# Will this change to a Trainium2 kernel pass its check?

The kernel runs 3 model parts in a row (granite350, mixerl, yuan) on the 8 cores of one Trainium2 chip. It is written with Tile and Bass and kept as a source tree under src/, which a build step joins into one file. The check builds it, runs it in the instruction-level simulator with the race detector on, and compares the outputs with a reference. The source before the change passes.

## The change

~~~diff
--- a/src/common/arena.py
+++ b/src/common/arena.py
@@ -2,7 +2,7 @@
 from src.common.isa import BANK, BF, F32, P
 CONSTS = {
     "ident": ((128,), BF), "mask": ((128,), BF), "mask_t": ((2, 128), BF), "ones": ((128,), F32), "neg": ((128,), F32),
-    "onesb": ((128,), BF), "negb": ((128,), BF), "half": ((8,), F32), "rows": ((128,), BF), "cols": ((36,), F32),
+    "onesb": ((128,), BF), "negb": ((128,), BF), "half": ((8,), F32), "rows": ((128,), BF), "cols": ((60,), F32),
 }
 GRANITE_W = {"g_wo": ((8, 128), BF), "g_wgu": ((8, 512), BF), "g_wd": ((2, 1024), BF)}
 MIXER_W = {"m_wtu": ((3, 512), BF), "m_wtd": ((4, 384), BF), "m_wup": ((8, 512), BF), "m_wdn": ((4, 1024), BF), "m_vec": ((5, 128), BF)}
@@ -17,7 +17,7 @@
     "g_nm": ((2,), BF), "g_p": ((8, 2, 128), BF), "g_rs": ((2,), F32), "g_mixn": ((128,), BF),
 }
 GRANITE_FFN = {
-    "g_xs": ((8, 128), BF), "g_mix": ((8, 128), BF), "g_mixg": ((3, 8, 128), BF), "g_x1n": ((8, 128), F32), "g_x1b": ((128,), BF),
+    "g_xs": ((8, 128), BF), "g_mix": ((8, 128), BF), "g_mixg": ((3, 8, 128), BF), "g_x1n": ((8, 128), F32), "g_x1b": ((2, 128), BF),
     "g_junk1": ((8, 128), BF), "g_x1": ((8, 65), F32), "g_x1g": ((3, 8, 65), F32), "g_hr": ((8,), F32), "g_cc": ((8,), F32),
     "g_th": ((256,), F32), "g_tmp": ((256,), F32), "g_hid": ((256,), BF), "g_hidt": ((2, 128), BF),
 }
--- a/src/common/columns.py
+++ b/src/common/columns.py
@@ -1,13 +1,15 @@
 from src.common.isa import BF
-ROWS = {"g_a": 0, "g_m": 8, "b_tu": 9, "b_td": 13, "b_up": 16, "y_g": 20}
-COUNT = 36
-def turn(k, bank, at):
+ROWS = {"g_a": 0, "g_m": 32, "b_tu": 33, "b_td": 37, "b_up": 40, "y_g": 44}
+GROUPS = [(0, 8), (32, 60)]
+COUNT = 60
+def turn(k, g, bank, at):
     nc, m = k.nc, k.t
     pe, act, dve, pool = at
-    turned = bank[:].bitcast(BF)[:, 0:COUNT]
-    nc.tensor.transpose(turned, m.rows[0:COUNT, :], m.ident[0:COUNT, 0:COUNT]).then_inc(k.pe, 1)
+    a, b = GROUPS[g]
+    turned = bank[:].bitcast(BF)[:, 0 : b - a]
+    nc.tensor.transpose(turned, m.rows[a:b, :], m.ident[a:b, a:b]).then_inc(k.pe, 1)
     nc.vector.wait_ge(k.pe, pe + 1)
-    nc.vector.tensor_copy(m.cols[:], turned).then_inc(k.dve, 1)
+    nc.vector.tensor_copy(m.cols[:, a:b], turned).then_inc(k.dve, 1)
     return pe + 1, act, dve + 1, pool
 def col(k, name, i=0):
     return k.t.cols[:, ROWS[name] + i : ROWS[name] + i + 1]
--- a/src/common/parts.py
+++ b/src/common/parts.py
@@ -1,6 +1,7 @@
 from src.common import exchange, pe as group
 from src.common.isa import P
 SLOTS, PIECES = 3, 15
+GRANITE, MIXER, YUAN = (0, 1, 2, 3, 4, 8, 9, 10), (5, 6, 7), (11, 12, 13, 14)
 def spread(k, q, at, banks, left):
     nc, s = k.nc, q % SLOTS
     pe, act, dve, pool = at
--- a/src/granite350/ffn.py
+++ b/src/granite350/ffn.py
@@ -44,7 +44,7 @@
     for half, b in enumerate(banks):
         nc.tensor.wait_ge(*left["bank", b])
         group.product(nc, k.banks[b][:], [(m.g_hidt[:, j], m.g_wd[:, j, half * 512 : half * 512 + 512]) for j in range(2)]).then_inc(k.pe, 1)
-    at = parts.spread(k, t, (pe + 2, act, dve, pool), banks, left)
+    at = parts.spread(k, parts.GRANITE[t], (pe + 2, act, dve, pool), banks, left)
     if t + SLOTS < TILES:
         nc.gpsimd.wait_ge(*left["x1 read", t])
         exchange.credit(k, k.x1_ok[s])
--- a/src/granite350/finish.py
+++ b/src/granite350/finish.py
@@ -4,13 +4,13 @@
 from src.granite350.config import RESIDUAL
 def add(k, t, at, left):
     nc, m = k.nc, k.t
-    pe, act, dve, pool = parts.collect(k, t, at, GATE[0], left)
+    pe, act, dve, pool = parts.collect(k, parts.GRANITE[t], at, GATE[0], left)
     nc.vector.wait_ge(k.pe, pe)
     nc.vector.scalar_tensor_tensor(out=m.g_y[:, t], in0=k.banks[GATE[0]][:, 0:P], scalar=RESIDUAL, in1=m.g_x1n[:, t], op0=A.mult, op1=A.add).then_inc(k.dve, 1)
     left["y0", t] = left["bank", GATE[0]] = (k.dve, dve + 1)
     nc.gpsimd.wait_ge(k.dve, dve + 1)
     to, slot, landed = (m.g_yall0, t, k.y0_in[0]) if t < 3 else (m.g_yall1, t - 3, k.y0_in[1])
     exchange.gather(k, to[:, slot], m.g_y[:, t], landed)
-    parts.release(k, t, left)
+    parts.release(k, parts.GRANITE[t], left)
     return pe, act, dve + 1, pool
 
--- a/src/granite350/output.py
+++ b/src/granite350/output.py
@@ -25,7 +25,7 @@
     nc.vector.wait_ge(k.pe, pe + 1)
     nc.vector.scalar_tensor_tensor(out=m.g_x1n[:, t], in0=b, scalar=RESIDUAL, in1=m.g_xs[:, t], op0=A.mult, op1=A.add).then_inc(k.dve, 1)
     nc.vector.wait_ge(k.dve, dve + 1)
-    nc.vector.tensor_copy(m.g_x1b[:], m.g_x1n[:, t]).then_inc(k.dve, 1)
+    nc.vector.tensor_copy(m.g_x1b[:, t % 2], m.g_x1n[:, t]).then_inc(k.dve, 1)
     nc.scalar.wait_ge(k.dve, dve + 1)
     stat = m.g_x1[:, t, 64:65]
     nc.scalar.activation(out=m.g_junk1[:, t], in_=m.g_x1n[:, t], func=F.Square, scale=2.0**-4, accum_out=stat).then_inc(k.act, 1)
@@ -38,7 +38,8 @@
     b = k.banks[GATE[1]][:].bitcast(BF)[:, 0:P]
     nc.tensor.wait_ge(*left["x1", t])
     nc.tensor.wait_ge(*left["bank", GATE[1]])
-    group.turn(nc, b, [m.g_x1b[:]], m.ident).then_inc(k.pe, 1)
+    group.turn(nc, b, [m.g_x1b[:, t % 2]], m.ident).then_inc(k.pe, 1)
+    nc.scalar.wait_ge(*left["columns"])
     nc.scalar.wait_ge(k.pe, pe + 1)
     nc.scalar.activation(out=m.g_x1[:, t, 0:64].bitcast(BF), in_=b, func=F.Copy, scale=columns.col(k, "g_m")).then_inc(k.act, 1)
     left["bank", GATE[1]] = (k.act, act + 1)
--- a/src/granite350/plan.py
+++ b/src/granite350/plan.py
@@ -7,8 +7,9 @@
     "granite350_w_gate": (None, ALL), "granite350_w_up": (None, ALL), "granite350_w_down": (ALL, None), "granite350_g_m": (ALL,),
 }
 FIRST = 0
-LOAD = {"xs": 1, "rows": 2, "wqkv": 3, "rows of others": 7, "cs": 9, "wo": 15, "wgu": 18, "wd": 22}
+LOAD = {"xs": 1, "rows": 2, "wqkv": 3, "cs": 9, "wo": 15, "wgu": 18, "wd": 22}
 X = [0, 6, 8, 16, 17, 20, 21, 23]
+ROWS_OF_OTHERS = [7, 11, 12, 13, 14]
 STATS = [(0, 3), (3, 8)]
 COUNT = 24
 def loads(k):
--- a/src/granite350/prepare.py
+++ b/src/granite350/prepare.py
@@ -2,14 +2,14 @@
 from src.common.arena import PEAKS
 from src.common.isa import A
 from src.common.stream import RING
-from src.granite350.plan import LOAD
+from src.granite350.plan import LOAD, ROWS_OF_OTHERS
 def fold(k, at, left):
     nc, m = k.nc, k.t
     nc.tensor.wait_ge(*left["ident"])
-    for n in (2, 7, 11, 12, 13, 14):
-        nc.tensor.wait_ge(k.ring[n % RING], 16 * (n // RING + 1))
-    pe, act, dve, pool = columns.turn(k, k.banks[PEAKS], at)
-    left["columns"] = left["bank", PEAKS] = (k.dve, dve)
+    n = LOAD["rows"]
+    nc.tensor.wait_ge(k.ring[n % RING], 16 * (n // RING + 1))
+    pe, act, dve, pool = columns.turn(k, 0, k.banks[PEAKS], at)
+    left["bank", PEAKS] = (k.dve, dve)
     for n in range(LOAD["wqkv"], LOAD["wqkv"] + 3):
         nc.vector.wait_ge(k.ring[n % RING], 16 * (n // RING + 1))
     nc.vector.wait_ge(k.dve, dve)
@@ -17,4 +17,12 @@
         nc.vector.tensor_scalar(out=m.g_wqkv[:, c], in0=m.g_wqkv[:, c], scalar1=columns.col(k, "g_a", c), scalar2=None, op0=A.mult).then_inc(k.dve, 1)
     left["w_qkv"] = (k.dve, dve + 8)
     return pe, act, dve + 8, pool
+def others(k, at, left):
+    nc = k.nc
+    for n in ROWS_OF_OTHERS:
+        nc.tensor.wait_ge(k.ring[n % RING], 16 * (n // RING + 1))
+    nc.tensor.wait_ge(*left["bank", PEAKS])
+    at = columns.turn(k, 1, k.banks[PEAKS], at)
+    left["columns"] = left["bank", PEAKS] = (k.dve, at[2])
+    return at
 
--- a/src/mixerl/channels.py
+++ b/src/mixerl/channels.py
@@ -2,7 +2,7 @@
 from src.common.arena import HIDDEN, MIXED_UP
 from src.common.isa import A, BF, F, P
 from src.common.stream import RING
-from src.mixerl.config import FIRST_PIECE, TILES
+from src.mixerl.config import TILES
 from src.mixerl.plan import LOAD
 def hand_out(k, at, left):
     nc, m = k.nc, k.t
@@ -54,5 +54,5 @@
                 nc.tensor.wait_ge(*left["hid", j])
             mm = nc.tensor.matmul(k.banks[b][:], lhsT=m.m_hid[:, j, i * P : i * P + P], rhs=m.m_wdn[:, j, half * 512 : half * 512 + 512], start=j == 0, stop=j == 3)
         mm.then_inc(k.pe, 1)
-    return parts.spread(k, FIRST_PIECE + i, (pe + 2, act, dve, pool), banks, left)
+    return parts.spread(k, parts.MIXER[i], (pe + 2, act, dve, pool), banks, left)
 
--- a/src/mixerl/config.py
+++ b/src/mixerl/config.py
@@ -1,4 +1,3 @@
 TOKENS, TILES = 384, 3
 EPS = 1e-6
-FIRST_PIECE = 8
 
--- a/src/mixerl/finish.py
+++ b/src/mixerl/finish.py
@@ -1,11 +1,10 @@
 from src.common import exchange, parts, pe as group
 from src.common.arena import HIDDEN, MIXED_UP
 from src.common.isa import A, BF, F, P
-from src.mixerl.config import FIRST_PIECE
 def add(k, i, at, left):
     nc, m = k.nc, k.t
     bank = MIXED_UP[i % 2]
-    pe, act, dve, pool = parts.collect(k, FIRST_PIECE + i, at, bank, left)
+    pe, act, dve, pool = parts.collect(k, parts.MIXER[i], at, bank, left)
     nc.vector.wait_ge(*left["x2 + b"])
     nc.vector.wait_ge(k.pe, pe)
     nc.vector.tensor_tensor(out=m.m_y[:, i], in0=k.banks[bank][:, 0:P], in1=m.m_x2[:, i], op=A.add).then_inc(k.dve, 1)
@@ -14,7 +13,7 @@
 def send(k, i, at, left):
     k.nc.gpsimd.wait_ge(*left["y1", i])
     exchange.gather(k, k.t.m_yall[:, i], k.t.m_y[:, i], k.y1_in)
-    parts.release(k, FIRST_PIECE + i, left)
+    parts.release(k, parts.MIXER[i], left)
     return at
 def hand_over(k, i, at, left):
     nc, m = k.nc, k.t
--- /dev/null
+++ b/src/order.py
@@ -0,0 +1,23 @@
+ORDER = [
+    ("consts",), ("turn", 0), ("prepare",), ("squares", 0), ("scales", 0), ("turn", 1), ("project", 0), ("others",), ("squares", 1), ("project", 1),
+    ("split", 0), ("peak", 0, 0), ("split", 1), ("turn", 2), ("scales", 1), ("row", 0), ("turn", 3), ("peak", 1, 0), ("project", 2), ("weights", 0),
+    ("norm", 0), ("row", 1), ("split", 2), ("project", 3), ("mix", 0), ("peak", 2, 0), ("send", 0), ("weights", 1), ("norm", 1), ("split", 3),
+    ("peak", 2, 1), ("turn", 4), ("mix", 1), ("turn", 5), ("send", 1), ("row", 2), ("resid", 0), ("project", 4), ("rturn", 0), ("peak", 3, 0),
+    ("weights", 2), ("norm", 2), ("peak", 3, 1), ("resid", 1), ("project", 5), ("row", 3), ("rturn", 1), ("mix", 2), ("split", 4), ("gate", 0),
+    ("turn", 6), ("peak", 4, 0), ("weights", 3), ("peak", 4, 1), ("norm", 3), ("hturn", 0), ("send", 2), ("split", 5), ("peak", 4, 2), ("resid", 2),
+    ("down", 0), ("peak", 4, 3), ("rturn", 2), ("mix", 3), ("row", 4), ("gate", 1), ("peak", 5, 0), ("fold", 0), ("project", 6), ("hturn", 1),
+    ("peak", 5, 1), ("weights", 4), ("split", 6), ("norm", 4), ("peak", 5, 2), ("down", 1), ("peak", 5, 3), ("mix", 4), ("turn", 7), ("row", 5),
+    ("gate", 2), ("peak", 6, 0), ("project", 7), ("fold", 1), ("send", 3), ("hturn", 2), ("peak", 6, 1), ("send", 4), ("weights", 5), ("add", 1),
+    ("peak", 6, 2), ("down", 2), ("peak", 6, 3), ("split", 7), ("row", 6), ("norm", 5), ("add", 0), ("peak", 7, 0), ("resid", 3), ("mix", 5),
+    ("peak", 7, 1), ("resid", 4), ("rturn", 3), ("peak", 7, 2), ("mstat", 0, 1), ("add", 2), ("peak", 7, 3), ("mstat", 0, 0), ("mstat", 0, 2),
+    ("send", 5), ("weights", 6), ("row", 7), ("norm", 6), ("gate", 3), ("mcenter", 0), ("mix", 6), ("mscale", 0), ("weights", 7), ("send", 6),
+    ("rturn", 4), ("hturn", 3), ("mup",), ("norm", 7), ("mix", 7), ("resid", 5), ("down", 3), ("mdn", 0), ("mdn", 1), ("mstat", 1, 0), ("mdn", 2),
+    ("send", 7), ("mstat", 1, 1), ("mstat", 1, 2), ("gate", 4), ("hturn", 4), ("mcenter", 1), ("add", 3), ("mscale", 1), ("rturn", 5), ("resid", 6),
+    ("mout",), ("resid", 7), ("down", 4), ("gate", 5), ("rturn", 6), ("hturn", 5), ("fold", 2), ("rturn", 7), ("add", 4), ("fold", 3), ("fold", 4),
+    ("mcup", 2), ("mcup", 3), ("fold", 5), ("mcup", 0), ("mcup", 1), ("mcdn", 0), ("mcdn", 1), ("gate", 6), ("mbias",), ("madd", 0), ("fold", 6),
+    ("msend", 0), ("down", 5), ("madd", 1), ("mhand", 0), ("hturn", 6), ("mcdn", 2), ("msend", 1), ("down", 6), ("mhand", 1), ("gate", 7),
+    ("hturn", 7), ("madd", 2), ("msend", 2), ("down", 7), ("add", 6), ("add", 5), ("fold", 7), ("add", 7), ("yscale", 0), ("ygate", 0, 0),
+    ("ygate", 0, 1), ("yhid", 0, 0), ("yhid", 0, 1), ("yscale", 1), ("ygate", 1, 1), ("yturn", 0), ("ygate", 1, 0), ("yhid", 1, 1), ("yhid", 1, 0),
+    ("ydn", 0, 0), ("yturn", 1), ("ydn", 0, 1), ("ydn", 1, 0), ("yadd", 0, 0), ("ydn", 1, 1), ("yadd", 0, 1), ("yadd", 1, 0), ("yadd", 1, 1),
+]
+
--- a/src/schedule.py
+++ b/src/schedule.py
@@ -1,9 +1,10 @@
-from src.common import consts, exchange, stream
+from src import order
+from src.common import consts, stream
 from src.granite350 import attend, ffn, finish as granite_finish, front, output, plan as granite_plan, prepare, scales
 from src.mixerl import channels, finish as mixer_finish, norm, plan as mixer_plan, tokens
 from src.yuan import down, fold, gate, plan as yuan_plan
 STEPS = {
-    "consts": consts.emit, "prepare": prepare.fold, "squares": scales.squares, "scales": scales.scales, "turn": front.turn, "project": front.project, "split": front.split,
+    "consts": consts.emit, "prepare": prepare.fold, "others": prepare.others, "squares": scales.squares, "scales": scales.scales, "turn": front.turn, "project": front.project, "split": front.split,
     "peak": attend.peak, "row": attend.row, "weights": attend.weights, "norm": attend.norm, "mix": attend.mix, "send": output.send_mix,
     "resid": output.residual, "rturn": output.turn, "gate": ffn.gate, "hturn": ffn.turn, "down": ffn.down, "add": granite_finish.add,
     "mstat": norm.stats, "mcenter": norm.center, "mscale": norm.scale, "mup": tokens.up, "mdn": tokens.down,
@@ -11,28 +12,6 @@
     "mhand": mixer_finish.hand_over, "msend": mixer_finish.send,
     "fold": fold.fold, "yscale": gate.scales, "ygate": gate.gate, "yhid": gate.hidden, "yturn": gate.turn, "ydn": down.down, "yadd": down.add,
 }
-def front_of(t):
-    return [("project", t), ("split", t), *[("peak", t, j) for j in range(len(attend.jobs(t)))], ("row", t), ("weights", t), ("norm", t), ("mix", t), ("send", t)]
-ORDER = [("consts",), ("squares", 0), ("turn", 0), ("prepare",), ("squares", 1), ("scales", 0), ("turn", 1), ("scales", 1)]
-for _t in range(8):
-    ORDER += [*front_of(_t), ("fold", _t)]
-    if _t < 6:
-        ORDER += [("turn", _t + 2)]
-    if _t > 1:
-        ORDER += [("resid", _t - 2), ("rturn", _t - 2)]
-    if _t > 3:
-        ORDER += [("gate", _t - 4), ("hturn", _t - 4), ("down", _t - 4)]
-    if _t > 4:
-        ORDER += [("add", _t - 5)]
-ORDER += [("mstat", 0, 0), ("mstat", 0, 1), ("mstat", 0, 2), ("mcenter", 0), ("mscale", 0), ("mup",), ("mdn", 0), ("mdn", 1), ("mdn", 2)]
-ORDER += [("mstat", 1, 0), ("mstat", 1, 1), ("mstat", 1, 2), ("mcenter", 1), ("mscale", 1), ("mout",), ("mbias",)]
-ORDER += [("resid", 6), ("rturn", 6), ("gate", 4), ("hturn", 4), ("down", 4), ("mcup", 0), ("resid", 7), ("rturn", 7), ("add", 3)]
-for _t in range(5, 8):
-    ORDER += [("gate", _t), ("hturn", _t), ("down", _t), ("mcup", _t - 4), ("add", _t - 1)]
-ORDER += [("add", 7), ("mcdn", 0), ("mcdn", 1), ("mcdn", 2)]
-ORDER += [("madd", 0), ("mhand", 0), ("madd", 1), ("mhand", 1), ("msend", 0), ("msend", 1), ("madd", 2), ("msend", 2)]
-ORDER += [("yscale", 0), ("yscale", 1), ("ygate", 0, 0), ("yhid", 0, 0), ("ygate", 0, 1), ("yhid", 0, 1), ("ygate", 1, 0), ("yhid", 1, 0), ("yturn", 0)]
-ORDER += [("ygate", 1, 1), ("yhid", 1, 1), ("ydn", 0, 0), ("ydn", 0, 1), ("yturn", 1), ("yadd", 0, 0), ("ydn", 1, 0), ("yadd", 0, 1), ("ydn", 1, 1), ("yadd", 1, 0), ("yadd", 1, 1)]
 def run(k):
     stream.issue(k, granite_plan.loads(k), granite_plan.FIRST)
     stream.issue(k, mixer_plan.loads(k), mixer_plan.FIRST)
@@ -40,7 +19,7 @@
     left["yuan loads"] = yuan_plan.loads(k)
     stream.issue(k, left["yuan loads"][0:8], yuan_plan.FIRST)
     at = (0, 0, 0, 0)
-    for what, *args in ORDER:
+    for what, *args in order.ORDER:
         at = STEPS[what](k, *args, at, left)
     return at
 
--- a/src/yuan/config.py
+++ b/src/yuan/config.py
@@ -2,5 +2,4 @@
 EPS = 1e-6
 HIDDEN = 688
 BLOCKS = [(j * 128, min(128, 688 - j * 128)) for j in range(6)]
-FIRST_PIECE = 11
 
--- a/src/yuan/down.py
+++ b/src/yuan/down.py
@@ -1,7 +1,7 @@
 from src.common import exchange, parts, pe as group
 from src.common.isa import A, P
 from src.common.stream import RING
-from src.yuan.config import BLOCKS, FIRST_PIECE
+from src.yuan.config import BLOCKS
 from src.yuan.plan import LOAD
 def down(k, i, h, at, left):
     nc, m = k.nc, k.t
@@ -14,10 +14,10 @@
         cols = slice(h * 1024 + q * 512, h * 1024 + q * 512 + 512)
         nc.tensor.wait_ge(*left["bank", b])
         group.product(nc, k.banks[b][:], [(m.y_hidt[0:n, i, j], m.y_wd[0:n, j, cols]) for j, (_, n) in enumerate(BLOCKS)]).then_inc(k.pe, 1)
-    return parts.spread(k, FIRST_PIECE + 2 * i + h, (pe + 2, act, dve, pool), banks, left)
+    return parts.spread(k, parts.YUAN[2 * i + h], (pe + 2, act, dve, pool), banks, left)
 def add(k, i, h, at, left):
     nc, m = k.nc, k.t
-    q, bank = FIRST_PIECE + 2 * i + h, 4 * i + 1 + h
+    q, bank = parts.YUAN[2 * i + h], 4 * i + 1 + h
     pe, act, dve, pool = parts.collect(k, q, at, bank, left)
     nc.vector.wait_ge(k.pe, pe)
     nc.vector.tensor_tensor(out=m.y_y[:, i, h], in0=k.banks[bank][:, 0:P], in1=m.m_y[:, i], op=A.add).then_inc(k.dve, 1)
~~~

## Review

The change reorders the whole step list, renumbers the pieces of parts, splits the column transpose in two, widens cols to 60 and doubles g_x1b. Which tiles does arena.py lay over others, and which banks do the steps share?

~~~text
$ cat -n src/common/arena.py | sed -n '1,64p'
1	from types import SimpleNamespace
2	from src.common.isa import BANK, BF, F32, P
3	CONSTS = {
4	    "ident": ((128,), BF), "mask": ((128,), BF), "mask_t": ((2, 128), BF), "ones": ((128,), F32), "neg": ((128,), F32),
5	    "onesb": ((128,), BF), "negb": ((128,), BF), "half": ((8,), F32), "rows": ((128,), BF), "cols": ((36,), F32),
6	}
7	GRANITE_W = {"g_wo": ((8, 128), BF), "g_wgu": ((8, 512), BF), "g_wd": ((2, 1024), BF)}
8	MIXER_W = {"m_wtu": ((3, 512), BF), "m_wtd": ((4, 384), BF), "m_wup": ((8, 512), BF), "m_wdn": ((4, 1024), BF), "m_vec": ((5, 128), BF)}
9	YUAN_W = {"y_w": ((8, 1376), BF), "y_wd": ((6, 2048), BF), "y_stage": ((2, 1376), BF), "y_fold": ((2, 688), F32)}
10	KEPT = {
11	    "m_bs": ((2, 3, 6), F32), "m_bg": ((2, 3, 8, 6), F32), "g_yall0": ((3, 8, 128), BF), "g_yall1": ((5, 8, 128), BF),
12	    "g_y": ((8, 128), BF), "m_y": ((3, 128), BF), "part": ((3, 1024), BF), "parts": ((3, 8, 128), BF),
13	}
14	GRANITE_FRONT = {
15	    "g_x": ((8, 1024), BF), "g_wqkv": ((8, 256), BF), "g_cs": ((8, 2, 32), BF),     "g_rstd": ((8,), F32), "g_junk": ((8, 128), BF), "g_xt": ((2, 8, 128), BF), "g_ss": ((8,), F32), "g_ssg0": ((8, 3), F32), "g_ssg1": ((8, 5), F32), "g_csr": ((2, 32), F32), "g_t1": ((3, 2, 32), F32), "g_t2": ((3, 2, 32), F32),
16	    "g_qk": ((2, 192), BF), "g_q": ((8, 2, 128), BF), "g_k": ((1024,), BF), "g_v": ((8, 66), BF), "g_nmx": ((2, 2), F32),
17	    "g_nm": ((2,), BF), "g_p": ((8, 2, 128), BF), "g_rs": ((2,), F32), "g_mixn": ((128,), BF),
18	}
19	GRANITE_FFN = {
20	    "g_xs": ((8, 128), BF), "g_mix": ((8, 128), BF), "g_mixg": ((3, 8, 128), BF), "g_x1n": ((8, 128), F32), "g_x1b": ((128,), BF),
21	    "g_junk1": ((8, 128), BF), "g_x1": ((8, 65), F32), "g_x1g": ((3, 8, 65), F32), "g_hr": ((8,), F32), "g_cc": ((8,), F32),
22	    "g_th": ((256,), F32), "g_tmp": ((256,), F32), "g_hid": ((256,), BF), "g_hidt": ((2, 128), BF),
23	}
24	MIXER = {
25	    "m_mv": ((3, 2), F32), "m_rs": ((3,), F32), "m_h": ((3, 128), F32), "m_hb": ((3, 128), BF),
26	    "m_u": ((4, 128), BF), "m_x2": ((3, 128), F32), "m_h2t": ((384,), BF), "m_h2g": ((8, 384), BF), "m_hid": ((4, 384), BF),
27	    "m_yall": ((3, 8, 128), BF), "m_junk": ((2, 128), BF), "y_t": ((130,), F32), "y_g": ((8, 130), F32),
28	}
29	YUAN = {
30	    "y_hr": ((2,), F32), "y_cc": ((2,), F32), "y_th": ((2, 688), F32), "y_tmp": ((2, 688), F32), "y_hid": ((2, 688), BF),
31	    "y_hidt": ((2, 6, 128), BF), "y_y": ((2, 2, 128), BF), "y_yall0": ((2, 8, 128), BF), "y_yall1": ((2, 8, 128), BF),
32	}
33	LAYOUT = [
34	    ("consts", CONSTS, None), ("granite_w", GRANITE_W, None), ("mixer_w", MIXER_W, None), ("yuan_w", YUAN_W, None), ("kept", KEPT, None),
35	    ("front", GRANITE_FRONT, None), ("ffn", GRANITE_FFN, None), ("mixer", MIXER, "front"), ("yuan", YUAN, "ffn"),
36	]
37	SIZE = {BF: 2, F32: 4}
38	FRONT, PEAKS, WEIGHTS, MIXED, GATE = (0, 1), 2, (3, 4), 5, (6, 7)
39	HIDDEN, MIXED_UP = (0, 1, 2, 3), (4, 5)
40	def bytes_of(shape, dtype):
41	    n = SIZE[dtype]
42	    for d in shape:
43	        n *= d
44	    return (n + 31) // 32 * 32
45	def offsets():
46	    base, end, out = {}, 0, {}
47	    for region, tensors, on in LAYOUT:
48	        at = base[region] = end if on is None else base[on]
49	        for name, (shape, dtype) in tensors.items():
50	            out[name] = at
51	            at += bytes_of(shape, dtype)
52	        end = max(end, at)
53	    return out, end
54	def slab_of(nc):
55	    return nc.sbuf_tensor("slab", [P, offsets()[1] // 4], F32)
56	def open_slab(nc):
57	    table, size = offsets()
58	    start = nc.sbuf_base - size
59	    assert start % 32 == 0
60	    return SimpleNamespace(
61	        **{name: nc.alloc_sbuf_tensor_at(name, [P, *shape], dtype, offset=start + table[name])
62	           for _, tensors, _ in LAYOUT for name, (shape, dtype) in tensors.items()})
63	def open_banks(nc):
64	    return [nc.alloc_psum_tensor(f"bank{i}", [P, BANK], F32) for i in range(8)]
~~~

The lines show mixer laid over front and yuan over ffn. Open hazards: banks, slot order of parts, engine order. For the piece numbers: how do spread, collect and release in parts.py order slots, credits and counts by q?

~~~text
$ cat -n src/common/parts.py | sed -n '1,29p'
1	from src.common import exchange, pe as group
2	from src.common.isa import P
3	SLOTS, PIECES = 3, 15
4	def spread(k, q, at, banks, left):
5	    nc, s = k.nc, q % SLOTS
6	    pe, act, dve, pool = at
7	    if q >= SLOTS:
8	        nc.vector.wait_ge(k.parts_ok[s], exchange.CREDIT * (q // SLOTS))
9	        nc.scalar.wait_ge(k.parts_ok[s], exchange.CREDIT * (q // SLOTS))
10	    nc.vector.wait_ge(k.pe, pe - 1)
11	    nc.vector.tensor_copy(k.t.part[:, s, 0:512], k.banks[banks[0]][:]).then_inc(k.dve, 1)
12	    nc.scalar.wait_ge(k.pe, pe)
13	    nc.scalar.copy(k.t.part[:, s, 512:1024], k.banks[banks[1]][:]).then_inc(k.act, 1)
14	    left["bank", banks[0]], left["bank", banks[1]] = (k.dve, dve + 1), (k.act, act + 1)
15	    nc.gpsimd.wait_ge(k.dve, dve + 1)
16	    nc.gpsimd.wait_ge(k.act, act + 1)
17	    exchange.scatter(k, k.t.parts[:, s], k.t.part[:, s], k.parts_in[s])
18	    return pe, act + 1, dve + 1, pool
19	def collect(k, q, at, bank, left):
20	    nc, s = k.nc, q % SLOTS
21	    nc.tensor.wait_ge(k.parts_in[s], exchange.PIECE * (q // SLOTS + 1))
22	    nc.tensor.wait_ge(*left["bank", bank])
23	    group.total(nc, k.banks[bank][:, 0:P], k.t.parts[:, s], k.t.ident).then_inc(k.pe, 1)
24	    left["parts read", q] = (k.pe, at[0] + 1)
25	    return at[0] + 1, at[1], at[2], at[3]
26	def release(k, q, left):
27	    if q + SLOTS < PIECES:
28	        k.nc.gpsimd.wait_ge(*left["parts read", q])
29	        exchange.credit(k, k.parts_ok[q % SLOTS])
~~~

parts.py shows slot q % 3 with credit counts CREDIT * (q // 3). How do residual and turn in output.py use g_x1b?

~~~text
$ cat -n src/granite350/output.py | sed -n '1,52p'
1	from src.common import columns, exchange, pe as group
2	from src.common.arena import GATE
3	from src.common.isa import A, BF, F, P
4	from src.common.stream import RING
5	from src.granite350.config import RESIDUAL, SLOTS, TILES
6	from src.granite350.plan import LOAD
7	def send_mix(k, t, at, left):
8	    nc, m, s = k.nc, k.t, t % SLOTS
9	    nc.gpsimd.wait_ge(*left["mix", t])
10	    if t >= SLOTS:
11	        nc.gpsimd.wait_ge(k.mix_ok[s], exchange.CREDIT * (t // SLOTS))
12	    exchange.gather(k, m.g_mixg[:, s], m.g_mix[:, t], k.mix_in[s])
13	    return at
14	def residual(k, t, at, left):
15	    nc, m, s = k.nc, k.t, t % SLOTS
16	    pe, act, dve, pool = at
17	    b = k.banks[GATE[0]][:, 0:P]
18	    n = LOAD["wo"]
19	    nc.tensor.wait_ge(k.ring[n % RING], 16 * (n // RING + 1))
20	    nc.tensor.wait_ge(k.mix_in[s], exchange.PIECE * (t // SLOTS + 1))
21	    nc.tensor.wait_ge(*left["bank", GATE[0]])
22	    group.product(nc, b, [(m.g_mixg[:, s, r], m.g_wo[:, r]) for r in range(8)]).then_inc(k.pe, 1)
23	    n = LOAD["xs"]
24	    nc.vector.wait_ge(k.ring[n % RING], 16 * (n // RING + 1))
25	    nc.vector.wait_ge(k.pe, pe + 1)
26	    nc.vector.scalar_tensor_tensor(out=m.g_x1n[:, t], in0=b, scalar=RESIDUAL, in1=m.g_xs[:, t], op0=A.mult, op1=A.add).then_inc(k.dve, 1)
27	    nc.vector.wait_ge(k.dve, dve + 1)
28	    nc.vector.tensor_copy(m.g_x1b[:], m.g_x1n[:, t]).then_inc(k.dve, 1)
29	    nc.scalar.wait_ge(k.dve, dve + 1)
30	    stat = m.g_x1[:, t, 64:65]
31	    nc.scalar.activation(out=m.g_junk1[:, t], in_=m.g_x1n[:, t], func=F.Square, scale=2.0**-4, accum_out=stat).then_inc(k.act, 1)
32	    left["bank", GATE[0]] = (k.dve, dve + 1)
33	    left["x1", t], left["mix read", t] = (k.dve, dve + 2), (k.pe, pe + 1)
34	    return pe + 1, act + 1, dve + 2, pool
35	def turn(k, t, at, left):
36	    nc, m, s = k.nc, k.t, t % SLOTS
37	    pe, act, dve, pool = at
38	    b = k.banks[GATE[1]][:].bitcast(BF)[:, 0:P]
39	    nc.tensor.wait_ge(*left["x1", t])
40	    nc.tensor.wait_ge(*left["bank", GATE[1]])
41	    group.turn(nc, b, [m.g_x1b[:]], m.ident).then_inc(k.pe, 1)
42	    nc.scalar.wait_ge(k.pe, pe + 1)
43	    nc.scalar.activation(out=m.g_x1[:, t, 0:64].bitcast(BF), in_=b, func=F.Copy, scale=columns.col(k, "g_m")).then_inc(k.act, 1)
44	    left["bank", GATE[1]] = (k.act, act + 1)
45	    nc.gpsimd.wait_ge(k.act, act + 1)
46	    if t >= SLOTS:
47	        nc.gpsimd.wait_ge(k.x1_ok[s], exchange.CREDIT * (t // SLOTS))
48	    exchange.gather(k, m.g_x1g[:, s], m.g_x1[:, t], k.x1_in[s])
49	    if t + SLOTS < TILES:
50	        nc.gpsimd.wait_ge(*left["mix read", t])
51	        exchange.credit(k, k.mix_ok[s])
52	    return pe + 1, act + 1, dve, pool
~~~

How do gate, turn and down in ffn.py guard g_hid, g_hidt and the GATE banks between tiles?

~~~text
$ cat -n src/granite350/ffn.py | sed -n '1,51p'
1	from src.common import exchange, parts, pe as group, rms, swiglu
2	from src.common.arena import GATE
3	from src.common.isa import BF, P
4	from src.common.stream import RING
5	from src.granite350.config import EPS, HIDDEN, SLOTS, TILES
6	from src.granite350.plan import LOAD
7	def gate(k, t, at, left):
8	    nc, m, s = k.nc, k.t, t % SLOTS
9	    pe = at[0]
10	    g, u = (k.banks[b][:, 0:HIDDEN] for b in GATE)
11	    landed = (k.x1_in[s], exchange.PIECE * (t // SLOTS + 1))
12	    half_r, scale = m.g_hr[:, t : t + 1], m.g_cc[:, t : t + 1]
13	    at = rms.gate_scales(k, at, m.g_x1g[:, s, :, 64:65].rearrange("p r o -> p (r o)"), half_r, scale, EPS, landed)
14	    x = [m.g_x1g[:, s, r, 0:64].bitcast(BF) for r in range(8)]
15	    for n in (LOAD["wgu"], LOAD["wgu"] + 1):
16	        nc.tensor.wait_ge(k.ring[n % RING], 16 * (n // RING + 1))
17	    nc.tensor.wait_ge(*landed)
18	    for b, bank, c in ((g, GATE[0], 0), (u, GATE[1], HIDDEN)):
19	        nc.tensor.wait_ge(*left["bank", bank])
20	        group.product(nc, b, [(x[r], m.g_wgu[:, r, c : c + HIDDEN]) for r in range(8)]).then_inc(k.pe, 1)
21	    at = swiglu.activate(k, (pe + 2, *at[1:]), g, u, half_r, scale, m.g_th[:], m.g_tmp[:], m.g_hid[:], (at[3] - 1, at[3], pe + 1, pe + 2))
22	    left["hidden", t] = (k.dve, at[2])
23	    left["bank", GATE[0]] = left["bank", GATE[1]] = (k.dve, at[2])
24	    left["x1 read", t] = (k.pe, pe + 2)
25	    return at
26	def turn(k, t, at, left):
27	    nc, m = k.nc, k.t
28	    pe, act, dve, pool = at
29	    b = k.banks[GATE[0]][:].bitcast(BF)[:, 0:HIDDEN]
30	    nc.tensor.wait_ge(*left["hidden", t])
31	    nc.tensor.wait_ge(*left["bank", GATE[0]])
32	    group.turn(nc, b, [m.g_hid[:, j * P : j * P + P] for j in range(2)], m.ident).then_inc(k.pe, 1)
33	    nc.scalar.wait_ge(k.pe, pe + 1)
34	    nc.scalar.copy(m.g_hidt[:].rearrange("p j n -> p (j n)"), b).then_inc(k.act, 1)
35	    left["turned", t] = left["bank", GATE[0]] = (k.act, act + 1)
36	    return pe + 1, act + 1, dve, pool
37	def down(k, t, at, left):
38	    nc, m, s = k.nc, k.t, t % SLOTS
39	    pe, act, dve, pool = at
40	    n = LOAD["wd"]
41	    nc.tensor.wait_ge(k.ring[n % RING], 16 * (n // RING + 1))
42	    nc.tensor.wait_ge(*left["turned", t])
43	    banks = GATE[1], GATE[0]
44	    for half, b in enumerate(banks):
45	        nc.tensor.wait_ge(*left["bank", b])
46	        group.product(nc, k.banks[b][:], [(m.g_hidt[:, j], m.g_wd[:, j, half * 512 : half * 512 + 512]) for j in range(2)]).then_inc(k.pe, 1)
47	    at = parts.spread(k, t, (pe + 2, act, dve, pool), banks, left)
48	    if t + SLOTS < TILES:
49	        nc.gpsimd.wait_ge(*left["x1 read", t])
50	        exchange.credit(k, k.x1_ok[s])
51	    return at
~~~

In the new list mup stands between weights 7 and norm 7. In tokens.py, which banks do up and down take, and would they overwrite bank 5 before norm 7?

~~~text
$ cat -n src/mixerl/tokens.py | sed -n '1,39p'
1	from src.common import columns, pe as group
2	from src.common.arena import HIDDEN, MIXED_UP
3	from src.common.isa import A, F, P
4	from src.common.stream import RING
5	from src.mixerl.config import TILES
6	from src.mixerl.plan import LOAD
7	def up(k, at, left):
8	    nc, m = k.nc, k.t
9	    pe, act, dve, pool = at
10	    n = LOAD["wtu"]
11	    nc.tensor.wait_ge(k.ring[n % RING], 16 * (n // RING + 1))
12	    for i in range(TILES):
13	        nc.tensor.wait_ge(*left["h", 0, i])
14	        for j, b in enumerate(HIDDEN):
15	            if i == 0:
16	                nc.tensor.wait_ge(*left["bank", b])
17	            mm = nc.tensor.matmul(k.banks[b][:, 0:P], lhsT=m.m_wtu[:, i, j * P : j * P + P], rhs=m.m_hb[:, i], start=i == 0, stop=i == TILES - 1)
18	            if i == TILES - 1:
19	                mm.then_inc(k.pe, 1)
20	    for j, b in enumerate(HIDDEN):
21	        nc.scalar.wait_ge(k.pe, pe + j + 1)
22	        nc.scalar.activation(out=m.m_u[:, j], in_=k.banks[b][:, 0:P], func=F.Gelu_apprx_tanh, bias=columns.col(k, "b_tu", j)).then_inc(k.act, 1)
23	        left["bank", b] = (k.act, act + j + 1)
24	    left["u"] = (k.act, act + 4)
25	    return pe + 4, act + 4, dve, pool
26	def down(k, i, at, left):
27	    nc, m = k.nc, k.t
28	    pe, act, dve, pool = at
29	    n = LOAD["wtd"]
30	    bank = MIXED_UP[i % 2]
31	    nc.tensor.wait_ge(k.ring[n % RING], 16 * (n // RING + 1))
32	    nc.tensor.wait_ge(*left["u"])
33	    nc.tensor.wait_ge(*left["bank", bank])
34	    b = k.banks[bank][:, 0:P]
35	    group.product(nc, b, [(m.m_wtd[:, j, i * P : i * P + P], m.m_u[:, j]) for j in range(4)]).then_inc(k.pe, 1)
36	    nc.vector.wait_ge(k.pe, pe + 1)
37	    nc.vector.scalar_tensor_tensor(out=m.m_x2[:, i], in0=b, scalar=columns.col(k, "b_td", i), in1=m.g_y[:, i], op0=A.add, op1=A.add).then_inc(k.dve, 1)
38	    left["x2", i] = left["bank", bank] = (k.dve, dve + 1)
39	    return pe + 1, act, dve + 1, pool
~~~

Tokens up takes banks 0 to 3 with waits, so bank 5 is untouched. For the columns: what does fold in yuan/fold.py wait for before it reads them?

~~~text
$ cat -n src/yuan/fold.py | sed -n '1,26p'
1	from src.common import columns, stream
2	from src.common.isa import A, F
3	from src.common.stream import RING
4	from src.yuan.config import HIDDEN
5	from src.yuan.plan import LOAD
6	def fold(k, c, at, left):
7	    nc, m = k.nc, k.t
8	    pe, act, dve, pool = at
9	    nc.scalar.wait_ge(*left["columns"])
10	    nc.vector.wait_ge(*left["columns"])
11	    for i in range(2):
12	        cols, n = slice(i * HIDDEN, i * HIDDEN + HIDDEN), LOAD["w"] + 4 * c + i
13	        nc.scalar.wait_ge(k.ring[n % RING], 16 * (n // RING + 1))
14	        if c > 0:
15	            nc.scalar.wait_ge(k.fold, 2 * c - 1 + i)
16	        nc.scalar.activation(out=m.y_fold[:, i], in_=m.y_w[:, c, cols], func=F.Copy, scale=columns.col(k, "y_g", c)).then_inc(k.act, 1)
17	        n += 2
18	        nc.vector.wait_ge(k.ring[n % RING], 16 * (n // RING + 1))
19	        nc.vector.wait_ge(k.act, act + 1 + i)
20	        nc.vector.scalar_tensor_tensor(out=m.y_w[:, c, cols], in0=m.y_stage[:, c % 2, cols], scalar=columns.col(k, "y_g", 8 + c), in1=m.y_fold[:, i], op0=A.mult, op1=A.add).then_inc(k.fold, 1)
21	    if c < 6:
22	        nc.sync.wait_ge(k.fold, 2 * c + 2)
23	        stream.issue(k, left["yuan loads"][4 * c + 8 : 4 * c + 12], LOAD["w"] + 4 * c + 8)
24	    if c == 5:
25	        stream.issue(k, left["yuan loads"][32:], LOAD["wd"])
26	    return pe, act + 2, dve, pool
~~~

Which banks and tiles do scales, gate, hidden and turn in yuan/gate.py take?

~~~text
$ cat -n src/yuan/gate.py | sed -n '1,39p'
1	from src.common import exchange, pe as group, rms, swiglu
2	from src.common.isa import BF, P
3	from src.yuan.config import BLOCKS, EPS, HIDDEN
4	HALF = HIDDEN // 2
5	def scales(k, i, at, left):
6	    m = k.t
7	    sums = m.y_g[:, :, P + i : P + i + 1].rearrange("p r o -> p (r o)")
8	    at = rms.gate_scales(k, at, sums, m.y_hr[:, i : i + 1], m.y_cc[:, i : i + 1], EPS, (k.yt_in, exchange.PIECE))
9	    left["y scales", i] = at[3]
10	    return at
11	def gate(k, i, h, at, left):
12	    nc, m = k.nc, k.t
13	    pe, act, dve, pool = at
14	    x = [m.y_g[:, r, 64 * i : 64 * i + 64].bitcast(BF) for r in range(8)]
15	    nc.tensor.wait_ge(k.fold, 16)
16	    nc.tensor.wait_ge(k.yt_in, exchange.PIECE)
17	    for b, c in ((4 * i + h, h * HALF), (4 * i + 2 + h, HIDDEN + h * HALF)):
18	        nc.tensor.wait_ge(*left["bank", b])
19	        group.product(nc, k.banks[b][:, 0:HALF], [(x[r], m.y_w[:, r, c : c + HALF]) for r in range(8)]).then_inc(k.pe, 1)
20	    left["gates", i, h] = pe
21	    return pe + 2, act, dve, pool
22	def hidden(k, i, h, at, left):
23	    m, cols, pe = k.t, slice(h * HALF, h * HALF + HALF), left["gates", i, h]
24	    b = [k.banks[4 * i + 2 * j + h][:, 0:HALF] for j in range(2)]
25	    scaled = left["y scales", i]
26	    at = swiglu.activate(k, at, b[0], b[1], m.y_hr[:, i : i + 1], m.y_cc[:, i : i + 1], m.y_th[:, i, cols], m.y_tmp[:, i, cols], m.y_hid[:, i, cols], (scaled, scaled, pe + 1, pe + 2))
27	    left["bank", 4 * i + h] = left["bank", 4 * i + 2 + h] = left["y hidden", i, h] = (k.dve, at[2])
28	    return at
29	def turn(k, i, at, left):
30	    nc, m = k.nc, k.t
31	    pe, act, dve, pool = at
32	    b = k.banks[4 * i][:].bitcast(BF)
33	    nc.tensor.wait_ge(*left["y hidden", i, 1])
34	    group.turn(nc, b, [m.y_hid[:, i, a : a + n] for a, n in BLOCKS], m.ident).then_inc(k.pe, 1)
35	    nc.scalar.wait_ge(k.pe, pe + 1)
36	    nc.scalar.copy(m.y_hidt[:, i, 0:5].rearrange("p j n -> p (j n)"), b[:, 0:640]).then_inc(k.act, 1)
37	    nc.scalar.copy(m.y_hidt[0:48, i, 5], b[0:48, 640:768]).then_inc(k.act, 1)
38	    left["y turned", i] = left["bank", 4 * i] = (k.act, act + 2)
39	    return pe + 1, act + 2, dve, pool
~~~

Which banks do down and add in yuan/down.py use, and what is sent or released there?

~~~text
$ cat -n src/yuan/down.py | sed -n '1,28p'
1	from src.common import exchange, parts, pe as group
2	from src.common.isa import A, P
3	from src.common.stream import RING
4	from src.yuan.config import BLOCKS, FIRST_PIECE
5	from src.yuan.plan import LOAD
6	def down(k, i, h, at, left):
7	    nc, m = k.nc, k.t
8	    pe, act, dve, pool = at
9	    banks = (4 * i + 1, 4 * i + 2) if h == 0 else (4 * i + 3, 4 * i)
10	    for n in range(LOAD["wd"], LOAD["wd"] + 6):
11	        nc.tensor.wait_ge(k.ring[n % RING], 16 * (n // RING + 1))
12	    nc.tensor.wait_ge(*left["y turned", i])
13	    for q, b in enumerate(banks):
14	        cols = slice(h * 1024 + q * 512, h * 1024 + q * 512 + 512)
15	        nc.tensor.wait_ge(*left["bank", b])
16	        group.product(nc, k.banks[b][:], [(m.y_hidt[0:n, i, j], m.y_wd[0:n, j, cols]) for j, (_, n) in enumerate(BLOCKS)]).then_inc(k.pe, 1)
17	    return parts.spread(k, FIRST_PIECE + 2 * i + h, (pe + 2, act, dve, pool), banks, left)
18	def add(k, i, h, at, left):
19	    nc, m = k.nc, k.t
20	    q, bank = FIRST_PIECE + 2 * i + h, 4 * i + 1 + h
21	    pe, act, dve, pool = parts.collect(k, q, at, bank, left)
22	    nc.vector.wait_ge(k.pe, pe)
23	    nc.vector.tensor_tensor(out=m.y_y[:, i, h], in0=k.banks[bank][:, 0:P], in1=m.m_y[:, i], op=A.add).then_inc(k.dve, 1)
24	    left["bank", bank] = (k.dve, dve + 1)
25	    nc.gpsimd.wait_ge(k.dve, dve + 1)
26	    exchange.gather(k, (m.y_yall0, m.y_yall1)[i][:, h], m.y_y[:, i, h], k.y2_in[i])
27	    parts.release(k, q, left)
28	    return pe, act, dve + 1, pool
~~~

At which queue positions and into which partitions of the tile rows does granite350/plan.py load, against ROWS with g_m at 32?

~~~text
$ cat -n src/granite350/plan.py | sed -n '1,30p'
1	import concourse.bass as bass
2	from src.common.columns import ROWS
3	from src.common.isa import P
4	ALL, QUADS = ("core_a", "core_b", "hbm"), ("core_a", "core_b")
5	SPEC = {
6	    "granite350_w_q": (None, ALL), "granite350_w_k": (None, QUADS), "granite350_w_v": (None, QUADS), "granite350_w_o": (None, ALL),
7	    "granite350_w_gate": (None, ALL), "granite350_w_up": (None, ALL), "granite350_w_down": (ALL, None), "granite350_g_m": (ALL,),
8	}
9	FIRST = 0
10	LOAD = {"xs": 1, "rows": 2, "wqkv": 3, "rows of others": 7, "cs": 9, "wo": 15, "wgu": 18, "wd": 22}
11	X = [0, 6, 8, 16, 17, 20, 21, 23]
12	STATS = [(0, 3), (3, 8)]
13	COUNT = 24
14	def loads(k):
15	    m = k.t
16	    g = {n[len("granite350_") :]: v for n, v in k.ins.items() if n.startswith("granite350_")}
17	    rows = lambda name: g[name].rearrange("(c p) n -> p c n", p=P)
18	    core = k.nc.sync.partition_id()
19	    x = [(m.g_x[:, t], g["x"][t * P : t * P + P]) for t in range(8)]
20	    def row(to, name):
21	        src = k.ins[name].rearrange("(c p) -> c p", p=P)
22	        return m.rows[ROWS[to] : ROWS[to] + src.shape[0], :], src
23	    cs = [(m.g_cs[:, :, i], rows(n)) for i, n in enumerate(("cos", "sin"))]
24	    out = [x[0], (m.g_xs[:], rows("x")[:, :, bass.ds(core * P, P)]), row("g_a", "granite350_g_a")]
25	    out += [(m.g_wqkv[:, :, 0:128], rows("w_q")), (m.g_wqkv[:, :, 128:192], rows("w_k")), (m.g_wqkv[:, :, 192:256], rows("w_v"))]
26	    out += [x[1], row("g_m", "granite350_g_m"), x[2], *cs, row("b_tu", "mixerl_b_tu0"), row("b_td", "mixerl_b_td0"), row("b_up", "mixerl_b_c0up"), row("y_g", "yuan_g_m")]
27	    out += [(m.g_wo[:], rows("w_o")), x[3], x[4], (m.g_wgu[:, :, 0:256], rows("w_gate")), (m.g_wgu[:, :, 256:512], rows("w_up"))]
28	    out += [x[5], x[6], (m.g_wd[:], rows("w_down")), x[7]]
29	    assert len(out) == COUNT
30	    return out
~~~

New hazard: yuan/gate.py line 33 waits for the mark of hidden 1 1, while the new list runs yhid 1 1 before yhid 1 0. In swiglu.activate, which engine writes the hidden tile, and with which counts?

~~~text
$ cat -n src/common/swiglu.py | sed -n '1,14p'
1	from src.common.isa import A, F
2	def activate(k, at, g, u, half_r, scale, th, tmp, out, ready):
3	    nc = k.nc
4	    pe, act, dve, pool = at
5	    nc.scalar.wait_ge(k.pool, ready[0])
6	    nc.scalar.wait_ge(k.pe, ready[2])
7	    nc.scalar.activation(out=th, in_=g, func=F.Tanh, scale=half_r).then_inc(k.act, 1)
8	    nc.vector.wait_ge(k.act, act + 1)
9	    nc.vector.scalar_tensor_tensor(out=tmp, in0=th, scalar=1.0, in1=g, op0=A.add, op1=A.mult).then_inc(k.dve, 1)
10	    nc.vector.wait_ge(k.pool, ready[1])
11	    nc.vector.wait_ge(k.pe, ready[3])
12	    nc.vector.wait_ge(k.dve, dve + 1)
13	    nc.vector.scalar_tensor_tensor(out=out, in0=u, scalar=scale, in1=tmp, op0=A.mult, op1=A.mult).then_inc(k.dve, 1)
14	    return pe, act + 1, dve + 2, pool
~~~

swiglu.py lines 7 to 13 show ACT reading g and DVE reading g and u and writing the hidden tile, adding 2 to k.dve. Where does mix in attend.py release bank 5 (MIXED), which mdn 1 takes next, and which bank does mix write?

~~~text
$ cat -n src/granite350/attend.py | sed -n '75,95p'
75	def norm(k, t, at, left):
76	    nc, m = k.nc, k.t
77	    pe, act, dve, pool = at
78	    both = k.banks[MIXED][:, 0:256].rearrange("p (h n) -> p h n", h=2)
79	    nc.vector.wait_ge(*left["mixed", t])
80	    nc.vector.reciprocal(m.g_rs[:], both[:, :, 64:65].rearrange("p h o -> p (h o)")).then_inc(k.dve, 1)
81	    nc.vector.wait_ge(k.dve, dve + 1)
82	    for h in range(2):
83	        nc.vector.tensor_scalar(out=m.g_mixn[:, h * 64 : h * 64 + 64], in0=both[:, h, 0:64], scalar1=m.g_rs[:, h : h + 1], scalar2=None, op0=A.mult).then_inc(k.dve, 1)
84	    left["normed", t] = (k.dve, dve + 3)
85	    return pe, act, dve + 3, pool
86	def mix(k, t, at, left):
87	    nc, m = k.nc, k.t
88	    pe, act, dve, pool = at
89	    b = k.banks[MIXED][:].bitcast(BF)[:, 0:P]
90	    nc.tensor.wait_ge(*left["normed", t])
91	    group.turn(nc, b, [m.g_mixn[:]], m.ident).then_inc(k.pe, 1)
92	    nc.scalar.wait_ge(k.pe, pe + 1)
93	    nc.scalar.copy(m.g_mix[:, t], b).then_inc(k.act, 1)
94	    left["mix", t] = left["bank", MIXED] = (k.act, act + 1)
95	    return pe + 1, act + 1, dve, pool
~~~

With D the count before yhid 1 1, gate.py line 33 waits for D+2, while yhid 1 0 ends at D+4. Does the check report this missing wait?

## Verdict

1. The change replaces the step order, splits the column transpose, renumbers the pieces and doubles g_x1b.
2. Closed, pieces: slots 0, 1, 2 take 0,3,6,9,12 / 1,4,7,10,13 / 2,5,8,11,14 in order in spread and collect, each release before the next spread (parts.py 4-29).
3. Closed, columns: fold.py 9-10 and the added wait in rturn precede the column reads in fold and rturn; plan.py 24-26 gives loads 7 and 11 to 14.
4. Closed, banks: mup waits for banks 0 to 3 (tokens.py 15-16), mdn 1 for bank 5, released by mix 7. g_x1b: resid 5 follows rturn 3. gate 6 before down 5 spares g_hidt, since hturn 6 follows down 5.
5. Fires: before, yhid 1 0 preceded yhid 1 1, so the single wait of gate.py line 33, the mark of hidden 1 1, covered both halves. Now yhid 1 1 comes first. With D the dve count before it, yturn 1 waits for D+2, but yhid 1 0 ends at D+4 (swiglu.py 9-14). PE steps between are the ydn 0 0 products, which wait for y turned 0 and banks 1 and 2, all earlier marks.
6. PE transposes of y_hid[:, 1, 0:344] into bank 4 are thus not ordered with the DVE write of that half, nor with ACT and DVE reading gate product 1 0 in bank 4; gate.py 29-34 has no bank wait. This weighs most: data race.

Forecast: data race.

## The check

~~~text
tile_stack_granite350_mixerl_yuan.py: 34 modules, 997 lines
E   concourse.bass_interp.WorkerRaceCondition: Worker process crashed during simulation: 1 (exit code 1), 2 (exit code 1), 3 (exit code 1), 4 (exit code 1), 5 (exit code 1), 6 (exit code 1), 7 (exit code 1), 8 (exit code 1)
E   Worker 1 raised bass_rust.RaceCondition: Single-core race (core 0)
E   READ(timed_kernel/y_hid_176) without proper synchronization with prior op WRITE(timed_kernel/y_hid_176) which is DVE instruction #262, but this READ is only synchronized with DVE instructions through #260.
E   Prior Instruction I-2622 : DVE TensorScalarPtr wait:S[dve]>=245 out=[dt.bfloat16@timed_kernel/y_hid_176_set+688:[[1376, 128], [1, 344]]] in=[dt.float32@bank6_set:[[512, 128], [1, 344]], dt.float32@timed_kernel/y_cc_173_set+1:[[2, 128], [1, 1]], dt.float32@timed_kernel/y_tmp_175_set+688:[[1376, 128], [1, 344]]] op0=AluOpType.mult reverse0=False op1=AluOpType.mult reverse1=False apply_transpose=False is_tensor_scalar_addr=False is_scalar_tensor_tensor=True is_tensor_tensor_scan=False negate_second_output=False  update:S[dve]++1 layer=timed_kernel
E   Current Instruction I-2654 :  PE Matmult wait:S[dve]>=244 out=[dt.bfloat16@bank4_set:[[1024, 128], [1, 128]]] in=[dt.bfloat16@timed_kernel/ident_94_set:[[128, 128], [1, 128]], dt.bfloat16@timed_kernel/y_hid_176_set+688:[[1376, 128], [1, 128]]] start_tensor_calc=True stop_tensor_calc=True is_transpose=True tile_size=(128, 128) tile_position=(0, 0)  layer=timed_kernel
E   Prior WRITE AP: PhysicalAccessPattern(ap=[[1376, 128], [1, 344]], offset=688, dtype=dt.bfloat16, dynamic_ap_info=None, memref='timed_kernel/y_hid_176', memsetref='timed_kernel/y_hid_176_set', shape_register=None, bass_ap=None)
E   Current READ AP: PhysicalAccessPattern(ap=[[1376, 128], [1, 128]], offset=688, dtype=dt.bfloat16, dynamic_ap_info=None, memref='timed_kernel/y_hid_176', memsetref='timed_kernel/y_hid_176_set', shape_register=None, bass_ap=None)
E   Shadow view of prior WRITE:1077
E   Shadow view of current READ:1085
E   Prior Instruction Traceback:
E     File "test_sim_stack_granite350_mixerl_yuan.py", line 1161, in test_tile_stack_granite350_mixerl_yuan
E       _rtest()
E     File "test_sim_stack_granite350_mixerl_yuan.py", line 867, in test_tile_stack_granite350_mixerl_yuan
E       _ret = tile_stack_granite350_mixerl_yuan_kernel(tc, ins, outs)
E     File "src/main.py:14, in tile_stack_granite350_mixerl_yuan_kernel
E       schedule__run(k)
E     File "src/schedule.py:23, in schedule__run
E       at = schedule__STEPS[what](k, *args, at, left)
E     File "src/yuan/gate.py:26, in yuan_gate__hidden
E       at = common_swiglu__activate(k, at, b[0], b[1], m.y_hr[:, i : i + 1], m.y_cc[:, i : i + 1], m.y_th[:, i, cols], m.y_tmp[:, i, cols], m.y_hid[:, i, cols], (scaled, scaled, pe + 1, pe + 2))
E     File "src/common/swiglu.py:13, in common_swiglu__activate
E       nc.vector.scalar_tensor_tensor(out=out, in0=u, scalar=scale, in1=tmp, op0=common_isa__A.mult, op1=common_isa__A.mult).then_inc(k.dve, 1)
E   Current Instruction Traceback:
E     File "test_sim_stack_granite350_mixerl_yuan.py", line 1161, in test_tile_stack_granite350_mixerl_yuan
E       _rtest()
E     File "test_sim_stack_granite350_mixerl_yuan.py", line 867, in test_tile_stack_granite350_mixerl_yuan
E       _ret = tile_stack_granite350_mixerl_yuan_kernel(tc, ins, outs)
E     File "src/main.py:14, in tile_stack_granite350_mixerl_yuan_kernel
E       schedule__run(k)
E     File "src/schedule.py:23, in schedule__run
E       at = schedule__STEPS[what](k, *args, at, left)
E     File "src/yuan/gate.py:34, in yuan_gate__turn
E       common_pe__turn(nc, b, [m.y_hid[:, i, a : a + n] for a, n in yuan_config__BLOCKS], m.ident).then_inc(k.pe, 1)
E     File "src/common/pe.py:9, in common_pe__turn
E       last = nc.tensor.transpose(out[0:cols, at : at + rows], b, ident[0:rows, 0:rows])
E   caused by RuntimeError: in instruction I-2654: OpDebugInfo(OpDebugInfoData { op_name: None, tensorizer_id: None, filename: Some("tile_stack_granite350_mixerl_yuan.py"), lineno: Some(146), bass_funcname: Some("common_pe__turn"), kernel_name: Some("test_tile_stack_granite350_mixerl_yuan:timed_kernel"), 
E   (The other workers' errors are in this exception's `raised`, and on stderr.)
1 failed
~~~

## Finding the cause

The check did report the missing wait: the PE transpose I-2654 reads y_hid at offset 688 with S[dve]>=244, while DVE write I-2622 is not covered. Does a wait for the marks of both halves in gate.py turn let the changed kernel pass?

The race message names PE transpose I-2654 (src/yuan/gate.py line 34, yturn 1) reading y_hid[:, 1] from offset 688, synchronized with DVE through instruction #260, while the write is #262, I-2622 (swiglu.py line 13, yhid 1 0). Line 33 of gate.py waits only for left["y hidden", i, 1]. In the old list yhid 1 0 stood before yhid 1 1, so that one mark covered both halves. In src/order.py the pair is ("yhid", 1, 1), ("yhid", 1, 0): each adds 2 to k.dve, so the mark of half 1 is 244 and that of half 0 is 246. The same short wait lets PE write bank 4 while gate product 1 0 is still read there.

~~~diff
--- a/src/yuan/gate.py
+++ b/src/yuan/gate.py
@@ -30,7 +30,8 @@
     nc, m = k.nc, k.t
     pe, act, dve, pool = at
     b = k.banks[4 * i][:].bitcast(BF)
-    nc.tensor.wait_ge(*left["y hidden", i, 1])
+    for h in range(2):
+        nc.tensor.wait_ge(*left["y hidden", i, h])
     group.turn(nc, b, [m.y_hid[:, i, a : a + n] for a, n in BLOCKS], m.ident).then_inc(k.pe, 1)
     nc.scalar.wait_ge(k.pe, pe + 1)
     nc.scalar.copy(m.y_hidt[:, i, 0:5].rearrange("p j n -> p (j n)"), b[:, 0:640]).then_inc(k.act, 1)
~~~

The PE transposes of yturn 1 wait for S[dve]>=246, after the write of half 0 and the reads of bank 4. The race on y_hid should go away, and the kernel likely passes with the new order kept, as the other waits that were read hold in that order.

~~~text
tile_stack_granite350_mixerl_yuan.py: 34 modules, 998 lines
Relative error of output 0 in the simulator: 1.575e-03
Relative error of output 1 in the simulator: 3.305e-03
Relative error of output 2 in the simulator: 4.399e-03
1 passed
~~~

## Why

In src/yuan/gate.py, turn transposes both halves of y_hid[:, i] on PE but waited for one mark, left["y hidden", i, 1]. src/order.py puts ("yhid", 1, 1) before ("yhid", 1, 0), and swiglu.activate adds 2 to k.dve in each, so for i = 1 the mark of half 1 no longer covered half 0. The check raised RaceCondition: the PE read I-2654 waited for S[dve]>=244, while the write I-2622 from yhid 1 0 was DVE #262, past #260. With a wait for each half and the new order kept, the check passed. The conflict on bank 4, argued from the lines, was not isolated: the same patch orders both.

Before the change and in the version that passed, the waits of yturn 1 covered the later of its two yhid marks; in the version that failed, its wait covered only the earlier.

Read before the verdict: src/common/arena.py:1-64, src/common/parts.py:1-29, src/granite350/output.py:1-52, src/granite350/ffn.py:1-51, src/mixerl/tokens.py:1-39, src/yuan/fold.py:1-26, src/yuan/gate.py:1-39, src/yuan/down.py:1-28, src/granite350/plan.py:1-30, src/common/swiglu.py:1-14, src/granite350/attend.py:75-95.
